# Will this change to a Trainium2 kernel pass its check?

The kernel runs 3 model parts in a row (olmo, olmoed, whisper) on the 8 cores of one Trainium2 chip. It is written with Tile and Bass and kept as a source tree under src/, which a build step joins into one file. The check builds it, runs it in the instruction-level simulator with the race detector on, and compares the outputs with a reference. The source before the change passes.

## The change

~~~diff
--- a/src/common/arena.py
+++ b/src/common/arena.py
@@ -52,4 +52,6 @@
         return self.arena.bank(self.names.get(at, at), shape, dtype, name)
     def next(self, shape, dtype=F32):
         return self.arena.bank(next(self.turn), shape, dtype)
+    def take_turns(self, turn):
+        self.turn = cycle(turn)
 
--- a/src/olmo/attention.py
+++ b/src/olmo/attention.py
@@ -15,8 +15,7 @@
 def scale_keys(k, i):
     kh = k.tile(f"kh{i}", [P, CW], area="attn")
     src = k.turned["k", i][:].rearrange("p n e -> p (n e)")
-    eng = (k.nc.vector, k.nc.gpsimd)[i]
-    eng.tensor_scalar(out=kh[:], in0=src, scalar1=k.rsc[i][:, 1:2], scalar2=SM_SCALE, op0=ALU.mult, op1=ALU.mult)
+    k.nc.vector.tensor_scalar(out=kh[:], in0=src, scalar1=k.rsc[i][:, 1:2], scalar2=SM_SCALE, op0=ALU.mult, op1=ALU.mult)
     return kh
 def heads_T(k, src, dst, i, bank, copy):
     ps = k.bank(4 * i + bank, [P, H, P], BF, "ht")
--- a/src/olmo/stages.py
+++ b/src/olmo/stages.py
@@ -1,7 +1,7 @@
 from src.common.handover import rows_to_all
 from src.common.isa import F32, P
 from src.common.order import Fill
-from src.common.products import copies, keep_warm, keep_warm_in
+from src.common.products import copies, keep_warm
 from src.common.rope import spread_angles
 from src.olmo.attention import (
     exps, heads_T, maxima, open_scores, probabilities, probs_T, qk_scales, scale_keys, scale_queries, scores, send_mix, softmax_tiles,
@@ -79,8 +79,8 @@
     k.stream(k.gu_loads[4:], behind=k.ex.let_go(k.ys[0][0:1, 0:1]), depth=DEPTH)
     qk_scales(k, 1)
     kh, qh = scale_keys(k, 1), scale_queries(k, 1)
+    x_part(k, 0)
     open_scores(k, 1)
-    x_part(k, 0)
     heads_T(k, kh, k.kT, 1, 3, dve)
     heads_T(k, qh, k.qT, 1, 0, act)
     scores(k, 1)
@@ -88,7 +88,6 @@
     for h in range(H):
         maxima(k, 1, h)
         exps(k, 1, h)
-    keep_warm_in(k, 4, k.x2ps[0, 0][:])
     for h in range(H):
         probabilities(k, 1, h)
     probs_T(k, 1)
@@ -135,12 +134,16 @@
     norm_and_add(k, 0, 2, k.tile("rows0", [P, CW])[:])
     rows_to_all(k, k.rows0[:], next_x)
     sent = k.ex.let_go(k.rows0[0:1, 0:1])
-    gate_up(k, 1, range(7, 14))
+    gate_up(k, 1, range(7, 11))
+    for t in range(11, 14):
+        k.fill.add(gate_up, k, 1, (t,))
+    k.fill.add(second_hidden, k)
+    down_units(k, 1, (6, 7), copies(k, "ADAD"))
+    return sent
+def second_hidden(k):
     k.nc.scalar.preload_act_table_set("silu_and_others")
     finish_hidden(k, 1, range(14, KT))
     k.nc.scalar.preload_act_table_set("natural_log_exp_and_others")
-    down_units(k, 1, (6, 7), copies(k, "ADAD"))
-    return sent
 def last_rows(k):
     k.ex.arrive("part1")
     own_sums(k, 1, 5)
--- a/src/olmoed/plan.py
+++ b/src/olmoed/plan.py
@@ -23,7 +23,8 @@
     "late": Span("rest", 26, 12.75, over=("out", "over_b")),
     "cols": Span("rest", 38.75, 1),
 }
-TURN = (0, 1, 2, 3, 4)
+TURN = (0, 1, 2, 3)
+TURN_LATER = (2, 3, 4, 0, 1)
 BANK = {"warm": 5, "sums0": 6, "sums1": 7}
 def receive(k, before):
     k.st_every = before.ssq_all[0]
--- a/src/olmoed/stages.py
+++ b/src/olmoed/stages.py
@@ -7,6 +7,7 @@
 from src.olmoed.constants import own_tokens, spread_expert_gain, spread_gates, spread_input_gain
 from src.olmoed.experts import exchange_hidden, gate_up_half, gather_tokens, hidden, token_rms
 from src.olmoed.loads import down_loads, expert_loads
+from src.olmoed.plan import TURN_LATER
 from src.olmoed.outproj import send_partial_rows, send_residual_rows
 from src.olmoed.qkv import input_rms, project, transpose_x
 from src.olmoed.routing import assign_slots, count_tokens, slot_scales, slots_on_partitions
@@ -24,26 +25,29 @@
     for i, w in enumerate((k.w_q, k.w_k)):
         project(k, k.ps_qk[i][:], w)
         row_sum(k, i)
-    sent = send_row_sums(k)
-    k.stream(expert_loads(k), behind=sent)
+    sent, loads = send_row_sums(k), expert_loads(k)
+    k.stream(loads[:6], behind=sent)
     for i in range(2):
         turn_heads(k, i)
     project(k, k.ps_v[:], k.w_v)
     value_rows(k)
+    k.fill.emit(3)
+    raw_scores(k)
     k.fill.emit(1)
-    raw_scores(k)
-    k.fill.emit(3)
+    k.banks.take_turns(TURN_LATER)
+    k.stream(loads[6:])
     norm_factors(k)
     k.fill.emit(3)
     attend(k)
 def partial_rows(k):
     send_partial_rows(k)
-    k.fill.drain()
+    k.fill.emit(3)
     spread_gates(k)
     spread_expert_gain(k)
     assign_slots(k)
     slots_on_partitions(k)
     count_tokens(k)
+    k.fill.drain()
 def finished_rows(k):
     send_residual_rows(k)
 def experts(k):
--- a/src/schedule.py
+++ b/src/schedule.py
@@ -29,11 +29,12 @@
         olmoed_constants(olmoed)
         olmoed.stream([olmoed_loads.small_load(olmoed)])
         olmo_stages.hidden(olmo)
+        loads = olmoed_loads.attention_loads(olmoed)
+        olmoed.stream(loads[:2])
         sent = olmo_stages.first_sums(olmo)
-        loads = olmoed_loads.attention_loads(olmoed)
-        olmoed.stream(loads[:2], behind=sent)
+        olmoed.stream(loads[2:4], behind=sent)
         sent = olmo_stages.first_rows(olmo, olmoed.x)
-        olmoed.stream(loads[2:], behind=sent)
+        olmoed.stream(loads[4:], behind=sent)
         olmoed.fill = olmo.fill
         olmoed_plan.receive(olmoed, olmo)
         olmoed_stages.prepare(olmoed)
~~~

## Review

The diff reorders bank turns, fill steps and load streams in src/olmoed/stages.py. Which fill steps, bank turns and stream calls surround the changed hunk in that file, and in what order do they stand before the change?

~~~text
$ cat -n src/olmoed/stages.py | sed -n '1,75p'
1	from src.common.isa import F32
2	from src.common.products import keep_warm
3	from src.olmoed.attention import (
4	    attend, norm_factors, raw_scores, rotation_tables, row_sum, send_row_sums, turn_heads, value_rows,
5	)
6	from src.olmoed.config import DC, F, T
7	from src.olmoed.constants import own_tokens, spread_expert_gain, spread_gates, spread_input_gain
8	from src.olmoed.experts import exchange_hidden, gate_up_half, gather_tokens, hidden, token_rms
9	from src.olmoed.loads import down_loads, expert_loads
10	from src.olmoed.outproj import send_partial_rows, send_residual_rows
11	from src.olmoed.qkv import input_rms, project, transpose_x
12	from src.olmoed.routing import assign_slots, count_tokens, slot_scales, slots_on_partitions
13	WAIT_UP = 8
14	def prepare(k):
15	    own_tokens(k)
16	    spread_input_gain(k)
17	    rotation_tables(k)
18	    k.tile("st", [T, 2], F32, "early")
19	    k.maps("qk")
20	def attention(k):
21	    transpose_x(k)
22	    input_rms(k)
23	    k.ps_qk, k.ps_v = [k.turn([T, DC]) for _ in range(2)], k.turn([T, DC])
24	    for i, w in enumerate((k.w_q, k.w_k)):
25	        project(k, k.ps_qk[i][:], w)
26	        row_sum(k, i)
27	    sent = send_row_sums(k)
28	    k.stream(expert_loads(k), behind=sent)
29	    for i in range(2):
30	        turn_heads(k, i)
31	    project(k, k.ps_v[:], k.w_v)
32	    value_rows(k)
33	    k.fill.emit(1)
34	    raw_scores(k)
35	    k.fill.emit(3)
36	    norm_factors(k)
37	    k.fill.emit(3)
38	    attend(k)
39	def partial_rows(k):
40	    send_partial_rows(k)
41	    k.fill.drain()
42	    spread_gates(k)
43	    spread_expert_gain(k)
44	    assign_slots(k)
45	    slots_on_partitions(k)
46	    count_tokens(k)
47	def finished_rows(k):
48	    send_residual_rows(k)
49	def experts(k):
50	    keep_warm(k, 10, "warm")
51	    gather_tokens(k)
52	    token_rms(k)
53	    k.ps_g, k.ps_u = k.turn([128, F]), k.turn([128, F])
54	    k.ps_last = [k.turn([128, F // 2]) for _ in range(2)]
55	    gate_up_half(k, 0)
56	    k.stream(down_loads(k))
57	    slot_scales(k)
58	    gate_up_half(k, 1, wait=WAIT_UP)
59	    hidden(k)
60	    exchange_hidden(k)
61	    keep_warm(k, 46, "warm")
~~~

Lines 23 to 41 of src/olmoed/stages.py show ps_qk and ps_v taken by k.turn, then fill emits of 1, 3 and 3 steps, and a drain. The diff changes the turn. Which lines take a bank by turn or by name, and which lines emit fill?

~~~text
$ grep -rnE '\.turn\(|TURN|\.next\(|\.bank\(|banks|fill\b|Fill|BANK|psum_names|def receive' src
src/olmoed/stages.py:23:    k.ps_qk, k.ps_v = [k.turn([T, DC]) for _ in range(2)], k.turn([T, DC])
src/olmoed/stages.py:33:    k.fill.emit(1)
src/olmoed/stages.py:35:    k.fill.emit(3)
src/olmoed/stages.py:37:    k.fill.emit(3)
src/olmoed/stages.py:41:    k.fill.drain()
src/olmoed/stages.py:53:    k.ps_g, k.ps_u = k.turn([128, F]), k.turn([128, F])
src/olmoed/stages.py:54:    k.ps_last = [k.turn([128, F // 2]) for _ in range(2)]
src/olmoed/down.py:7:    ps_y = [k.bank(f"sums{n}", [T, HALF], name="ps_y") for n in range(2)]
src/olmoed/down.py:14:        ps = k.turn([128, DT])
src/olmoed/down.py:24:    ps = k.turn([128, DT])
src/olmoed/down.py:41:    transposed(k, rows[s], k.turn([128, 4, 128], BF)[s], blocks, nc.vector.tensor_copy)
src/olmoed/down.py:43:    ps = k.turn([128, 4, T])
src/olmoed/experts.py:12:    banks = [k.turn([128, 4, 128]) for _ in range(4)]
src/olmoed/experts.py:16:                mm = gathered(k, n, i, k.take[:], banks[n][:, i])
src/olmoed/experts.py:20:            out = k.nc.vector.tensor_tensor(out=k.hT[n][:], in0=banks[n][:], in1=gain, op=ALU.mult)
src/olmoed/experts.py:21:            p.signal("emptied", out, [k.hT[n], banks[n], *([k.x2_tile, k.take, k.gm] if n == 3 else ())])
src/olmoed/experts.py:57:        transposed(k, k.hidT[:, 2 * n : 2 * n + 2], k.turn([128, 2, 128], BF), [hid[:, 256 * n + i : 256 * (n + 1) : 2] for i in range(2)], copy)
src/olmoed/routing.py:8:    ps = k.turn([T, n])
src/olmoed/routing.py:21:    transposed(k, put[:], k.turn([128, TEAM, T], BF), blocks, k.nc.vector.tensor_copy)
src/olmoed/routing.py:28:    ps = k.turn([1, 8 * X])
src/olmoed/routing.py:38:    ps = k.turn([128, XC + 1])
src/olmoed/overflow.py:23:    ps = k.bank("sums0", [T, DT], name="ps_y")
src/olmoed/overflow.py:41:        ps, ks = k.turn([128, 4, T]), slice(4 * n, 4 * n + 4)
src/olmoed/overflow.py:56:        ps = k.turn([T, F])
src/olmoed/overflow.py:68:    transposed(k, hidT[:], k.turn([128, 4, T], BF), [hid[:, i::4] for i in range(4)], nc.vector.tensor_copy)
src/olmoed/constants.py:14:    selector(g, k.tile("statsel", [2 * CORES, 2], F32, "const")[:], 2, fill=1.0 / D)
src/olmoed/constants.py:22:    ps = k.turn([128, 4, 4])
src/olmoed/constants.py:26:    ps = k.turn([128, 8, 2])
src/olmoed/constants.py:30:    ps = k.turn([T, X])
src/olmoed/plan.py:26:TURN = (0, 1, 2, 3, 4)
src/olmoed/plan.py:27:BANK = {"warm": 5, "sums0": 6, "sums1": 7}
src/olmoed/plan.py:28:def receive(k, before):
src/olmoed/outproj.py:7:    column_blocks(k, part, 512, "DADA", lambda n: k.turn([T, 512]), product)
src/olmoed/outproj.py:13:    column_blocks(k, rows, 512, "DADA", lambda n: k.turn([TR * STEP, 512]), product)
src/olmoed/attention.py:8:TURNS = [T, 2 * HL, HALF]
src/olmoed/attention.py:10:    ps = [k.turn([T, DC]) for _ in range(2)]
src/olmoed/attention.py:11:    spread_angles(k, k.turn([T, 1, 2, HALF]), "early")
src/olmoed/attention.py:12:    k.table = [[k.tile(f"g{m}{i}", TURNS, F32, "early") for m in "cs"] for i in range(2)]
src/olmoed/attention.py:19:    ps, mine = k.turn([2, T]), k.tile("st_mine", [2, T], F32, "early")
src/olmoed/attention.py:22:    tmp = [k.tile(f"rot_{m}", TURNS, F32, "junk", at=n) for n, m in enumerate("ab")]
(146 lines in all)
~~~

The capped list shows many turn users in src/olmoed and the tables at src/olmoed/plan.py lines 26 to 28; it did not show where fill is filled. The third hunk names src/olmo/stages.py. In what order do first_sums, first_rows and gate_up stand there?

~~~text
$ cat -n src/olmo/stages.py | sed -n '70,149p'
70	    send_mix(k, 0)
71	    query_or_key(k, "k", 1, range(13, KT))
72	    send_statistics(k, 1)
73	    k.stream(k.gu_loads[2:4], behind=k.ex.let_go(k.mixT[0][0:1, 0, 0:1]), depth=DEPTH)
74	    values(k, 1)
75	def output_projection(k):
76	    act, dve = copies(k, "AD")
77	    k.x2T = [k.tile(f"x2T{i}", [P, KT, P], area="over", at=4 * i) for i in range(NT)]
78	    o_project(k, 0)
79	    k.stream(k.gu_loads[4:], behind=k.ex.let_go(k.ys[0][0:1, 0:1]), depth=DEPTH)
80	    qk_scales(k, 1)
81	    kh, qh = scale_keys(k, 1), scale_queries(k, 1)
82	    open_scores(k, 1)
83	    x_part(k, 0)
84	    heads_T(k, kh, k.kT, 1, 3, dve)
85	    heads_T(k, qh, k.qT, 1, 0, act)
86	    scores(k, 1)
87	    softmax_tiles(k, 1)
88	    for h in range(H):
89	        maxima(k, 1, h)
90	        exps(k, 1, h)
91	    keep_warm_in(k, 4, k.x2ps[0, 0][:])
92	    for h in range(H):
93	        probabilities(k, 1, h)
94	    probs_T(k, 1)
95	    send_mix(k, 1)
96	    k.stream(k.down_loads, depth=DEPTH)
97	    late_constants(k)
98	def hidden(k):
99	    y_norm(k, 0)
100	    y_part(k, 0)
101	    gate_up_open(k, 0)
102	    gate_up(k, 0, range(0, 9))
103	    o_project(k, 1)
104	    load_own_rows(k)
105	    gate_up(k, 0, range(9, 11))
106	    x_part(k, 1)
107	    gate_up(k, 0, range(11, 14))
108	    k.nc.scalar.preload_act_table_set("silu_and_others")
109	    finish_hidden(k, 0, range(14, KT))
110	    k.nc.scalar.preload_act_table_set("natural_log_exp_and_others")
111	    for i in range(NT):
112	        k.ex.send(k.y_own[i][:], k.ys[i][:], "part0", rearrange="R (S t) c -> S (t R) c")
113	def first_sums(k):
114	    k.tile("late", [P, 4, CW], F32, area="over", at=24)
115	    k.part = [[k.tile(f"part{i}_{n}", [P, 512], area="over", at=12 + 4 * i + n) for n in range(4)] for i in range(NT)]
116	    down = down_by_arrival(k, 0, (0, 1, 2, 3), copies(k, "ADAD"))
117	    for _ in range(2):
118	        next(down)
119	    y_norm(k, 1)
120	    y_part(k, 1)
121	    gate_up_open(k, 1)
122	    gate_up(k, 1, (0,))
123	    next(down)
124	    gate_up(k, 1, (1,))
125	    next(down)
126	    next(down)
127	    k.ex.arrive("part0")
128	    return k.ex.let_go(*(t[0:1, 0:1] for t in k.part[0]))
129	def first_rows(k, next_x):
130	    gate_up(k, 1, range(2, 6))
131	    square_rows(k, fold_partials(k, 0, 1), 0)
132	    own_sums(k, 0, 0)
133	    own_rows(k, 0)
134	    gate_up(k, 1, (6,))
135	    norm_and_add(k, 0, 2, k.tile("rows0", [P, CW])[:])
136	    rows_to_all(k, k.rows0[:], next_x)
137	    sent = k.ex.let_go(k.rows0[0:1, 0:1])
138	    gate_up(k, 1, range(7, 14))
139	    k.nc.scalar.preload_act_table_set("silu_and_others")
140	    finish_hidden(k, 1, range(14, KT))
141	    k.nc.scalar.preload_act_table_set("natural_log_exp_and_others")
142	    down_units(k, 1, (6, 7), copies(k, "ADAD"))
143	    return sent
144	def last_rows(k):
145	    k.ex.arrive("part1")
146	    own_sums(k, 1, 5)
147	    own_rows(k, 1)
148	    square_rows(k, fold_partials(k, 1, 5), 1)
149	    norm_and_add(k, 1, 5, k.out_all[:, 0, :])
~~~

The capped list pointed to TURN, BANK and receive at lines 26 to 28 of src/olmoed/plan.py, a file the diff changes. Which memory areas does the second kernel place over which, which bank numbers do the names hold, and what does receive take from the kernel before?

~~~text
$ cat -n src/olmoed/plan.py | sed -n '1,60p'
1	from src.common.arena import Span
2	from src.common.exchange import Phase
3	from src.common.isa import CORES
4	from src.olmo.plan import flat
5	from src.olmoed.config import DT, F, T, TEAM
6	AREAS = {
7	    "gu0": Span("low"),
8	    "attn": Span("high"),
9	    "gu1": Span("mid", 0, 64, over=("attn",)),
10	    "const": Span("const", 5.75, 2.25),
11	    "early": Span("low", 0, 16, over=("gu0",)),
12	    "xT": Span("turn", 0, 4),
13	    "junk": Span("turn", 12, 4),
14	    "rows": Span("turn", 20, 4),
15	    "hidden": Span("turn", 0, 12, over=("xT",)),
16	    "over_a": Span("turn", 12, over=("junk", "rows")),
17	    "over_c": Span("turn", 0, 12, over=("xT", "hidden")),
18	    "tail": Span("turn", 12, over=("junk", "rows", "over_a")),
19	    "x": Span("rest", 0, 4),
20	    "slots": Span("rest", 22.5, 3.5),
21	    "out": Span("rest", 26, 4),
22	    "over_b": Span("rest", 26, 12.75, over=("out",)),
23	    "late": Span("rest", 26, 12.75, over=("out", "over_b")),
24	    "cols": Span("rest", 38.75, 1),
25	}
26	TURN = (0, 1, 2, 3, 4)
27	BANK = {"warm": 5, "sums0": 6, "sums1": 7}
28	def receive(k, before):
29	    k.st_every = before.ssq_all[0]
30	    k.parts, k.x2, k.x2_tile = flat(before.y_all1), flat(before.mix_all0), before.mix_all0
31	    k.hid_all = k.parts.rearrange("p (r f) -> p r f", r=TEAM)
32	OVERFLOW = Phase("over_c", {"over_every": ([128, CORES, F],)}, sets=("over",))
33	SUMS = Phase("hidden", {"halves": ([T, CORES, DT],)}, sets=("y",))
~~~

src/olmo/stages.py lines 138 to 143 show the gate_up tail, finish_hidden and down_units, but the fill length is not in them; src/olmoed/plan.py lines 7 to 11 place early over gu0, and gu1 over attn. Which lines define Fill and the stream and area classes?

~~~text
$ grep -rnE 'class |def (down|gate_up|finish_hidden|x_part|open_scores|add|emit|drain|stream|let_go|keep_warm|own_sums|attention_loads|expert_loads|y_part|fold_part|square_rows|o_project|maps|turn)|^AREAS|fill\.add' src
src/olmoed/down.py:5:def down(k):
src/olmoed/down.py:53:def add_tokens(k, ps_y, r, dn):
src/olmoed/down.py:55:def add_to(k, ps_y, lhsT, rhs, start=False, stop=False):
src/olmoed/experts.py:29:def gate_up_half(k, c, wait=0):
src/olmoed/plan.py:6:AREAS = {
src/olmoed/attention.py:21:def turn_heads(k, i):
src/olmoed/loads.py:20:def gate_up_loads(k, c, names, experts=range(XC)):
src/olmoed/loads.py:32:def down_loads(k):
src/olmoed/loads.py:54:def attention_loads(k):
src/olmoed/loads.py:56:def expert_loads(k):
src/whisper/cross_kv.py:7:class CrossKV:
src/whisper/cross_kv.py:15:            self.fill.add(unit[what[0]], int(what[1]), int(what[2:] or 0))
src/whisper/plan.py:5:AREAS = {
src/whisper/loads.py:38:def down_loads(k):
src/common/products.py:28:def keep_warm(k, n, bank, cols=512):
src/common/products.py:33:def keep_warm_in(k, n, ps):
src/common/handover.py:6:def add_halves(k, halves, x):
src/common/place.py:9:class Side:
src/common/arena.py:8:class Span(NamedTuple):
src/common/arena.py:21:class Area:
src/common/arena.py:39:class Arena:
src/common/arena.py:48:class Banks:
src/common/route.py:7:class Peer(NamedTuple):
src/common/route.py:11:class Core:
src/common/stream.py:4:class Load:
src/common/stream.py:18:class Stream:
src/common/order.py:2:class Pipeline:
src/common/order.py:21:class Fill:
src/common/order.py:24:    def add(self, fn, *args):
src/common/order.py:26:    def emit(self, n):
src/common/order.py:30:    def drain(self):
src/common/constants.py:16:class Constants:
src/common/exchange.py:8:class Phase(NamedTuple):
src/common/exchange.py:15:class Exchange:
src/common/exchange.py:49:    def let_go(self, *places):
src/common/program.py:6:class Program:
src/common/program.py:12:class Layer:
src/common/program.py:29:    def maps(self, *names):
src/common/program.py:34:    def turn(self, shape, dtype=F32):
src/build.py:43:class Module:
(58 lines in all)
~~~

The list was cut before src/olmo, but showed Fill at src/common/order.py line 21. Fill in src/olmo/stages.py receives gate_up steps in the diff. Within src/olmo, which tiles and PSUM banks are used?

~~~text
$ grep -rnE 'def (down|gate_up|finish_hidden|x_part|open_scores|fold_part|square_rows|own_)|bank\(|fill|area=|gu_acts|Span\(|x2ps|BANK|keep_warm|streamed|wait=' src/olmo
src/olmo/stages.py:4:from src.common.products import copies, keep_warm, keep_warm_in
src/olmo/stages.py:21:    k.fill = Fill()
src/olmo/stages.py:26:    k.tile("xT", [P, KT, T], area="xT")
src/olmo/stages.py:28:    k.tile("qT", [P, H, T], area="attn")
src/olmo/stages.py:29:    k.tile("kT", [P, H, T], area="attn")
src/olmo/stages.py:31:    k.maps("qkv", "rsc", "sm", "sc", "pr", "pn", "pts", "mixT", "x2ps", "yn", "ys", "gu", "hT", "fs", "own_ss")
src/olmo/stages.py:35:    keep_warm(k, 10, 7)
src/olmo/stages.py:37:    keep_warm(k, 5, 7)
src/olmo/stages.py:39:    spread_angles(k, k.bank(3, [P, NT, 2, 64], F32, "ang"), "rows")
src/olmo/stages.py:77:    k.x2T = [k.tile(f"x2T{i}", [P, KT, P], area="over", at=4 * i) for i in range(NT)]
src/olmo/stages.py:91:    keep_warm_in(k, 4, k.x2ps[0, 0][:])
src/olmo/stages.py:114:    k.tile("late", [P, 4, CW], F32, area="over", at=24)
src/olmo/stages.py:115:    k.part = [[k.tile(f"part{i}_{n}", [P, 512], area="over", at=12 + 4 * i + n) for n in range(4)] for i in range(NT)]
src/olmo/final.py:4:def fold_partials(k, i, bank):
src/olmo/final.py:5:    ps = k.bank(bank, [P, CW], F32, "fo")
src/olmo/final.py:10:def square_rows(k, y, i):
src/olmo/final.py:16:    tot = k.bank(bank, [P, 1], F32, "ft")
src/olmo/constants.py:7:    g.memset(k.tile("rep8", [8, P], area="const")[:], 0.0)
src/olmo/constants.py:13:    select(g, k.blk[:], [[-8, 16], [0, 8]], 1, keep=ALU.is_ge, fill=0.0)
src/olmo/constants.py:14:    select(g, k.blk[:], [[8, 16], [0, 8]], -1, base=7, keep=ALU.is_ge, fill=0.0)
src/olmo/constants.py:15:    g.memset(k.tile("fold", [P, P + 8], area="const")[:], 0.0)
src/olmo/constants.py:21:        ps = k.bank(bank + n, [P, 2 - n, CW], F32, "gb")
src/olmo/constants.py:26:    ps = k.bank(bank, [P, CW], F32, "gm")
src/olmo/plan.py:6:    "gate_up": Span("low"),
src/olmo/plan.py:7:    "attn": Span("mid", 0, 12),
src/olmo/plan.py:8:    "down": Span("mid", over=("attn",)),
src/olmo/plan.py:9:    "x": Span("high", 0, 8),
src/olmo/plan.py:10:    "xT": Span("high", 8, 8),
src/olmo/plan.py:11:    "rope": Span("high", 16, 14),
src/olmo/plan.py:12:    "rows": Span("high", 30, 2),
src/olmo/plan.py:13:    "over": Span("turn"),
src/olmo/plan.py:14:    "const": Span("const", 4.5, 1.25),
src/olmo/plan.py:15:    "recv": Span("rest", 4, 18.5),
src/olmo/plan.py:16:    "small": Span("rest", 30),
src/olmo/plan.py:18:GU_BANKS = ((0, 1, 2, 3), (4, 5, 6, 7))
src/olmo/attention.py:7:    ps, rsc = k.bank(4 * i, [P, 2], F32, "tot"), k.tile(f"rsc{i}", [P, 2], F32)
src/olmo/attention.py:12:    qh = k.tile(f"qh{i}", [P, CW], area="attn")
src/olmo/attention.py:16:    kh = k.tile(f"kh{i}", [P, CW], area="attn")
src/olmo/attention.py:22:    ps = k.bank(4 * i + bank, [P, H, P], BF, "ht")
src/olmo/attention.py:24:def open_scores(k, i):
(80 lines in all)
~~~

GU_BANKS at src/olmo/plan.py line 18 gives banks 4 to 7 in its second group, and gate_up lies in low as early and gu0 do. The definitions of gate_up and down_units were cut off. Which lines of src/olmo use GU_BANKS, and where are the gate_up weights, the down tiles and the loads for them set?

~~~text
$ grep -rnE 'GU_BANKS|def (gate_up|down|finish_hidden|x_part|values|attention_loads|expert_loads|stream|take|bank)|gu_loads|down_loads|fill\.(add|emit|drain)|let_go\(|\"(gate_up|down|low|early|gu0|gu1)\"|signal\(' src/olmo
src/olmo/stages.py:48:    k.stream([*k.value_loads, *o_loads(k), *k.gu_loads[:2]], behind=sent, depth=DEPTH)
src/olmo/stages.py:73:    k.stream(k.gu_loads[2:4], behind=k.ex.let_go(k.mixT[0][0:1, 0, 0:1]), depth=DEPTH)
src/olmo/stages.py:79:    k.stream(k.gu_loads[4:], behind=k.ex.let_go(k.ys[0][0:1, 0:1]), depth=DEPTH)
src/olmo/stages.py:96:    k.stream(k.down_loads, depth=DEPTH)
src/olmo/stages.py:128:    return k.ex.let_go(*(t[0:1, 0:1] for t in k.part[0]))
src/olmo/stages.py:137:    sent = k.ex.let_go(k.rows0[0:1, 0:1])
src/olmo/plan.py:6:    "gate_up": Span("low"),
src/olmo/plan.py:8:    "down": Span("mid", over=("attn",)),
src/olmo/plan.py:18:GU_BANKS = ((0, 1, 2, 3), (4, 5, 6, 7))
src/olmo/ffn.py:5:from src.olmo.plan import GU_BANKS
src/olmo/ffn.py:6:def gate_up_open(k, i):
src/olmo/ffn.py:7:    k.gu[i] = [k.bank(b, [P, 2, 2, P], F32, f"gu{i}") for b in GU_BANKS[i]]
src/olmo/ffn.py:9:def gate_up(k, i, ts):
src/olmo/ffn.py:14:def gate_up_step(k, i, j, t, m):
src/olmo/ffn.py:20:def finish_hidden(k, i, ts):
src/olmo/ffn.py:32:            p.signal("summed", mm, [*weights, k.x2T[i]] if last else ())
src/olmo/ffn.py:36:            p.signal("gated", nc.scalar.activation(sg[b % 2][:], ps[:, 0], AF.Silu))
src/olmo/ffn.py:39:            p.signal("ready", out, [k.hT[i][b], ps, *(sg if last else ())])
src/olmo/ffn.py:41:def down_sum(k, ps, i, n, ms):
src/olmo/ffn.py:45:def down_copy(k, ps, i, n, copy):
src/olmo/ffn.py:48:def down_by_arrival(k, i, banks, copies):
src/olmo/ffn.py:57:def down_units(k, i, banks, copies):
src/olmo/ffn.py:67:            k.fill.add(half, n, h)
src/olmo/loads.py:28:    k.wgu, k.wgu_tile, k.gu_loads = {}, {}, []
src/olmo/loads.py:33:            t = k.tile(f"w{'gu'[j]}{lo}", [P, hi - lo, 2, F], area="gate_up")
src/olmo/loads.py:35:            k.gu_loads.append(Load(*parts, piece=2048))
src/olmo/loads.py:38:    k.wd = [k.tile(f"wd{q}", [P, 2, D], area="down") for q in range(4)]
src/olmo/loads.py:40:    k.down_loads = [Load(*((t, t[:, j], src[:, 2 * q + j, :]) for j in range(2)), piece=2048) for q, t in enumerate(k.wd)]
src/olmo/qkv.py:36:def values(k, i, ts=range(KT)):
src/olmo/oproj.py:23:def x_part(k, i):
~~~

The grep placed gate_up, finish_hidden, down_units and their fill.add at src/olmo/ffn.py lines 6 to 67, with weights w in area gate_up. In that file, how many steps does down_units queue, which banks do the halves use, and when does finish_hidden free the weights and k.x2T?

~~~text
$ cat -n src/olmo/ffn.py | sed -n '1,72p'
1	from src.common.isa import AF, ALU, F32, P
2	from src.common.order import Pipeline
3	from src.common.products import contract
4	from src.olmo.config import FT, KT
5	from src.olmo.plan import GU_BANKS
6	def gate_up_open(k, i):
7	    k.gu[i] = [k.bank(b, [P, 2, 2, P], F32, f"gu{i}") for b in GU_BANKS[i]]
8	    k.gu_fresh |= {(i, b) for b in range(FT // 2)}
9	def gate_up(k, i, ts):
10	    for t in ts:
11	        for m in range(FT):
12	            for j in range(2):
13	                gate_up_step(k, i, j, t, m)
14	def gate_up_step(k, i, j, t, m):
15	    b, h = divmod(m, 2)
16	    fresh = (i, b) in k.gu_fresh
17	    k.gu_fresh.discard((i, b))
18	    weight, out = k.wgu[j, t // 2][:, t % 2, m * P : (m + 1) * P], k.gu[i][b][:, j, h]
19	    return k.nc.tensor.matmul(out, weight, k.x2T[i][:, t], start=fresh, stop=t == KT - 1, skip_group_check=True)
20	def finish_hidden(k, i, ts):
21	    nc = k.nc
22	    k.hT[i] = [k.tile(f"hT{i}_{b}", [P, 2, P], area="over", at=8 + 2 * i + b / 2) for b in range(FT // 2)]
23	    sg = [k.tile(f"sg{j}", [P, 2, P], F32) for j in range(2)]
24	    weights = list({id(w): w for w in (k.wgu_tile[j, t // 2] for t in ts for j in range(2))}.values())
25	    with Pipeline(k, f"gu{i}", "summed", "gated", "ready") as p:
26	        for b, ps in enumerate(k.gu[i]):
27	            last = b == FT // 2 - 1
28	            for h in range(2):
29	                for t in ts:
30	                    for j in range(2):
31	                        mm = gate_up_step(k, i, j, t, 2 * b + h)
32	            p.signal("summed", mm, [*weights, k.x2T[i]] if last else ())
33	            p.wait(nc.scalar, "summed")
34	            if b >= 2:
35	                p.wait(nc.scalar, "ready", b - 1)
36	            p.signal("gated", nc.scalar.activation(sg[b % 2][:], ps[:, 0], AF.Silu))
37	            p.wait(nc.vector, "gated")
38	            out = nc.vector.tensor_tensor(out=k.hT[i][b][:], in0=ps[:, 1], in1=sg[b % 2][:], op=ALU.mult)
39	            p.signal("ready", out, [k.hT[i][b], ps, *(sg if last else ())])
40	        p.wait(nc.gpsimd, "summed", 1)
41	def down_sum(k, ps, i, n, ms):
42	    hidden = lambda m: k.hT[i][m // 2][:, m % 2]
43	    weight = lambda m: k.wd[m // 2][:, m % 2, 512 * n : 512 * (n + 1)]
44	    contract(k, ps[:], hidden, weight, ms, ms[0] == 0, ms[-1] == FT - 1)
45	def down_copy(k, ps, i, n, copy):
46	    copy(k.part[i][n][:], ps[:])
47	    k.ex.send(k.part_all[i][:, 512 * n : 512 * (n + 1)], k.part[i][n][:], f"part{i}", rearrange="R (S t) f -> S (R t) f")
48	def down_by_arrival(k, i, banks, copies):
49	    ps = [k.bank(b, [P, 512], F32, "dn") for b in banks]
50	    for q in range(FT // 2):
51	        for n in range(4):
52	            down_sum(k, ps[n], i, n, range(2 * q, 2 * q + 2))
53	        yield
54	    for n in range(4):
55	        down_copy(k, ps[n], i, n, copies[n])
56	    yield
57	def down_units(k, i, banks, copies):
58	    def half(n, h):
59	        k.fill.flush()
60	        if h == 0:
61	            k.dn = k.bank(banks[n % 2], [P, 512], F32, "dn")
62	        down_sum(k, k.dn, i, n, range(4 * h, 4 * h + 4))
63	        if h == 1:
64	            k.fill.later(down_copy, k, k.dn, i, n, copies[n])
65	    for n in range(4):
66	        for h in range(2):
67	            k.fill.add(half, n, h)
~~~

src/olmo/ffn.py lines 57 to 67 queue 8 halves on two banks, and lines 24 to 32 signal the weights of t 14 and 15 and k.x2T. The changed order builds expert_loads before the queued gate_up steps. In src/olmoed/loads.py, does expert_loads create tiles at once, in which areas, and which loads are numbered below 6?

~~~text
$ cat -n src/olmoed/loads.py | sed -n '1,64p'
1	from src.common.rope import angle_load
2	from src.common.stream import Load, as_row
3	from src.olmoed.config import D, DC, DT, F, HL, KT, X, XC, XT
4	def small_load(k):
5	    ins = k.ins
6	    k.maps("w", "wd")
7	    k.tile("g_a_rows", [16, 4, 8, 4], area="rows")
8	    k.tile("gate_rows", [16, 8, X], area="rows")
9	    k.tile("g_m_rows", [16, 8, 8, 2], area="rows")
10	    k.tile("gqk_row", [1, 2, DC], area="rows")
11	    return Load(
12	        (k.g_a_rows, ins["g_a"].rearrange("(b a j f) -> a b j f", b=4, a=16, j=8)),
13	        *angle_load(k, "rows", 1).parts,
14	        (k.gate_rows, ins["gates"].rearrange("(a j) f -> a j f", a=16)),
15	        *((k.gqk_row, k.gqk_row[:, i], as_row(ins[g])) for i, g in enumerate(("g_qn", "g_kn"))),
16	        (k.g_m_rows, ins["g_m"].rearrange("(n a j f) -> a n j f", n=8, a=16, j=8)),
17	    )
18	def blocks(t, src):
19	    return Load(*((t, t[:, b], block) for b, block in enumerate(src)))
20	def gate_up_loads(k, c, names, experts=range(XC)):
21	    loads = []
22	    for n in names:
23	        for e in experts:
24	            at = 8 * e + 32 * (n == "w_up")
25	            src = k.ins[n][e].rearrange("(c i p j) f -> c i p j f", c=2, i=4, j=2)
26	            for h in range(2):
27	                t = k.tile(f"{n}{e}_{c}{h}", [128, 2, 2, F], area=f"gu{c}", at=at + 4 * h)
28	                loads.append(blocks(t, [src[c, 2 * h + i] for i in range(2)]))
29	                for i in range(2):
30	                    k.w[n, e, c, 2 * h + i] = t[:, i]
31	    return loads
32	def down_loads(k):
33	    loads = []
34	    for x in range(XT):
35	        src = k.ins["w_down"][x].rearrange("(h p j) f -> h p j f", h=2, j=2)
36	        for hs in [(0, 1)] if x < XT - 1 else [(0,), (1,)]:
37	            t = k.tile(f"wd{x}_{hs[0]}", [128, len(hs), 2, DT], area="gu0", at=4 * x + 2 * hs[0])
38	            loads.append(blocks(t, [src[h] for h in hs]))
39	            for h in hs:
40	                for j in range(2):
41	                    k.wd[x, 2 * h + j] = t[:, h - hs[0], j]
42	    return loads
43	def head_loads(k, name):
44	    src, w, loads = k.ins[name].rearrange("(b p i) n -> b p i n", b=4, i=4), [], []
45	    for h in range(2):
46	        t = k.tile(f"{name}_{h}", [128, 2, 4, DC], area="attn")
47	        loads.append(blocks(t, [src[2 * h + b] for b in range(2)]))
48	        w += [t[:, b, i] for b in range(2) for i in range(4)]
49	    setattr(k, name, w)
50	    return loads
51	def out_loads(k):
52	    k.w_o = [k.tile(f"w_o{h}", [128, D], area="attn") for h in range(HL)]
53	    return [Load((t, k.ins["w_o"][128 * h : 128 * h + 128, :]), piece=2048) for h, t in enumerate(k.w_o)]
54	def attention_loads(k):
55	    return [x for n in ("w_q", "w_k", "w_v") for x in head_loads(k, n)] + out_loads(k)
56	def expert_loads(k):
57	    return gate_up_loads(k, 0, ("w_gate",), (2, 3)) + gate_up_loads(k, 0, ("w_up",))
58	def late_expert_loads(k):
59	    return gate_up_loads(k, 0, ("w_gate",), (0, 1)) + gate_up_loads(k, 1, ("w_gate", "w_up"))
~~~

expert_loads creates its tiles at once: w_gate of experts 2 and 3 at 16 to 32, then w_up at 32 to 64 of gu0; the first 6 loads end at 40. Queued gate_up steps run after that creation. In src/common/arena.py, how is a tile or a bank created?

~~~text
$ cat -n src/common/arena.py | sed -n '1,60p'
1	from itertools import combinations, cycle
2	from typing import NamedTuple
3	from concourse import mybir
4	from src.common.isa import BF, F32, PSUM
5	KIB = 1024
6	ZONES = {"low": (0, 64), "mid": (64, 32), "high": (96, 32), "turn": (128, 32), "const": (160, 8), "rest": (168, 39.75)}
7	BANK_BYTES = 2048
8	class Span(NamedTuple):
9	    zone: str
10	    lo: float = 0
11	    size: float | None = None
12	    over: tuple = ()
13	    def range(self):
14	        start, whole = ZONES[self.zone]
15	        first = int((start + self.lo) * KIB)
16	        return first, first + int((whole - self.lo if self.size is None else self.size) * KIB)
17	def check_areas(layer, spans):
18	    for m, n in combinations(spans, 2):
19	        (a, b), (c, d) = spans[m].range(), spans[n].range()
20	        assert b <= c or d <= a or m in spans[n].over or n in spans[m].over, f"{layer}: areas {m} and {n} share bytes"
21	class Area:
22	    def __init__(self, pool, name, span):
23	        self.pool, self.name, self.places = pool, name, {}
24	        self.lo, self.hi = span.range()
25	        self.next = self.lo
26	    def tile(self, name, shape, dtype=BF, at=None):
27	        size = mybir.dt.size(dtype)
28	        for n in shape[1:]:
29	            size *= n
30	        size = -(-size // 32) * 32
31	        if at is not None:
32	            offset = self.lo + int(at * KIB)
33	        else:
34	            offset, room = self.places.setdefault(name, (self.next, size))
35	            assert size <= room, f"{name}: the first tile of this name was smaller"
36	            self.next = max(self.next, offset + room)
37	        assert self.lo <= offset and offset + size <= self.hi, f"{name}: area {self.name} is {offset + size - self.hi} bytes too small"
38	        return self.pool.tile(shape, dtype, name=name, tag=f"{name}_{offset}", offset=offset)
39	class Arena:
40	    def __init__(self, tc, stack):
41	        self.sbuf = stack.enter_context(tc.tile_pool(name="arena", bufs=1))
42	        self.psum = stack.enter_context(tc.tile_pool(name="banks", bufs=1, space=PSUM))
43	    def areas(self, layer, spans):
44	        check_areas(layer, spans)
45	        return {name: Area(self.sbuf, f"{layer}.{name}", span) for name, span in spans.items()}
46	    def bank(self, i, shape, dtype=F32, name="ps"):
47	        return self.psum.tile(shape, dtype, name=f"{name}_b{i}", tag=f"{name}_b{i}", offset=BANK_BYTES * i)
48	class Banks:
49	    def __init__(self, arena, names, turn):
50	        self.arena, self.names, self.turn = arena, names, cycle(turn)
51	    def tile(self, at, shape, dtype=F32, name="ps"):
52	        return self.arena.bank(self.names.get(at, at), shape, dtype, name)
53	    def next(self, shape, dtype=F32):
54	        return self.arena.bank(next(self.turn), shape, dtype)
~~~

Areas check spans and tile sizes; tiles and banks come from a pool at a fixed offset, so src/common/arena.py did not show release rules. Earlier output pointed to src/olmoed/attention.py for turns. Which turns do rotation_tables, row sums, turn_heads, value_rows, raw_scores and attend take, and until which reader is each bank live?

~~~text
$ cat -n src/olmoed/attention.py | sed -n '1,76p'
1	from src.common.isa import AF, ALU, BF, F32
2	from src.common.constants import NEG
3	from src.common.norms import inv_rms, send_sums, sum_squares
4	from src.common.products import row_on_all, transposed
5	from src.common.rope import HALF, rotate, spread_angles, tables
6	from src.common.softmax import exponents, normalize
7	from src.olmoed.config import DC, EPS, HD, HL, SCORE_SCALE, T
8	TURNS = [T, 2 * HL, HALF]
9	def rotation_tables(k):
10	    ps = [k.turn([T, DC]) for _ in range(2)]
11	    spread_angles(k, k.turn([T, 1, 2, HALF]), "early")
12	    k.table = [[k.tile(f"g{m}{i}", TURNS, F32, "early") for m in "cs"] for i in range(2)]
13	    for i, gain in enumerate(ps):
14	        row_on_all(k, gain[:], k.gqk_row[:, i])
15	        tables(k.nc.vector, gain[:], k.angles[:, 0], k.table[i])
16	def row_sum(k, i):
17	    sum_squares(k, k.st[:, i : i + 1], k.ps_qk[i][:], k.tile(f"st_junk{i}", [T, DC], F32, "early")[:], k.rstd[:])
18	def send_row_sums(k):
19	    ps, mine = k.turn([2, T]), k.tile("st_mine", [2, T], F32, "early")
20	    return send_sums(k, ps[:], mine[:], k.st[:], k.st_every[:], "sums")
21	def turn_heads(k, i):
22	    tmp = [k.tile(f"rot_{m}", TURNS, F32, "junk", at=n) for n, m in enumerate("ab")]
23	    k.qk[i] = k.tile(f"qk{i}", TURNS, area="early")
24	    rotate(k, k.qk[i], k.ps_qk[i][:], k.table[i], tmp, k.rstd[:])
25	def value_rows(k):
26	    k.tile("v", [T, HL, HD], area="early")
27	    k.nc.scalar.activation(out=k.v[:].rearrange("p h e -> p (h e)"), in_=k.ps_v[:], func=AF.Copy, scale=k.rstd[:])
28	def raw_scores(k):
29	    qkT, heads = k.tile("qkT", [HD, 2 * HL, T], area="early"), [k.qk[i][:, 2 * h : 2 * h + 2] for i in range(2) for h in range(HL)]
30	    blocks = [h.rearrange("p w e -> p (w e)") for h in heads]
31	    transposed(k, qkT[:], k.turn([HD, 2 * HL, T], BF), blocks, k.nc.vector.tensor_copy)
32	    k.ps_s = k.turn([T, HL, T])
33	    for h in range(HL):
34	        k.nc.tensor.matmul(k.ps_s[:, h], lhsT=qkT[:, h], rhs=qkT[:, HL + h], start=True, stop=True)
35	def norm_factors(k):
36	    ps = k.turn([T, T + 1])
37	    k.nc.tensor.matmul(ps[:, 0:T], lhsT=k.all_k[:], rhs=k.st_every[:], start=True, stop=True)
38	    k.nc.tensor.matmul(ps[:, T : T + 1], lhsT=k.st_every[:], rhs=k.statsel[:, 0:1], start=True, stop=True)
39	    inv_rms(k, k.tile("rn", [T, T + 1], F32, "early")[:], ps[:], EPS)
40	def attend(k):
41	    v = k.nc.vector
42	    s, p = k.tile("s", [T, HL, T], F32, "early"), k.tile("p", [T, HL, T], area="early")
43	    top, total = (k.tile(n, [T, HL], F32, "early") for n in ("top", "total"))
44	    for h in range(HL):
45	        at = slice(h, h + 1)
46	        v.scalar_tensor_tensor(out=s[:, h], in0=k.ps_s[:, h], scalar=k.rn[:, T : T + 1], in1=k.rn[:, 0:T], op0=ALU.mult, op1=ALU.mult)
47	        v.tensor_tensor_reduce(
48	            out=s[:, h], in0=s[:, h], in1=k.c.causal[:], scale=SCORE_SCALE, scalar=4 * NEG, op0=ALU.add, op1=ALU.max, accum_out=top[:, at]
49	        )
50	        v.tensor_scalar(out=top[:, at], in0=top[:, at], scalar1=-1.0, scalar2=None, op0=ALU.mult)
51	        exponents(k, s[:, h], s[:, h], top[:, at], total[:, at])
52	    for h in range(HL):
53	        normalize(k, p[:, h], s[:, h], total[:, h : h + 1], total[:, h : h + 1], v)
54	    pT = k.tile("pT", [T, HL, T], area="early")
55	    transposed(k, pT[:], k.turn([T, HL, T], BF), [p[:, h] for h in range(HL)], v.tensor_copy)
56	    ps = k.turn([HD, HL, T])
57	    for h in range(HL):
58	        k.nc.tensor.matmul(ps[:, h], lhsT=k.v[:, h], rhs=pT[:, h], start=True, stop=True)
59	    k.nc.scalar.copy(out=k.tile("mixT", [HD, HL, T], area="early")[:], in_=ps[:])
~~~

src/olmoed/attention.py lines 32 and 46 keep ps_s live across norm_factors, whose bank at line 36 becomes the first of TURN_LATER, bank 2. Lines 10, 11, 19, 31 take turns before it. From the import of src.olmoed.qkv in stages.py: how many turns do transpose_x and input_rms take, and is ps_s in bank 2?

~~~text
$ cat -n src/olmoed/qkv.py | sed -n '1,50p'
1	from src.common.isa import ALU, BF, F32, bcast_mid
2	from src.common.norms import inv_rms, sum_squares
3	from src.common.products import contract, transposes
4	from src.olmoed.config import D, EPS, KT, T
5	def transpose_x(k):
6	    k.tile("xT", [128, KT, T], area="xT")
7	    for q in range(4):
8	        ps, ks = k.turn([128, 4, T], BF), slice(4 * q, 4 * q + 4)
9	        transposes(k, ps, [k.x[:, 512 * q + j : 512 * (q + 1) : 4] for j in range(4)])
10	        k.nc.vector.tensor_tensor(out=k.xT[:, ks], in0=ps[:], in1=bcast_mid(k.ga[:, ks], T), op=ALU.mult)
11	def input_rms(k):
12	    k.tile("rstd", [T, 1], F32, "slots")
13	    sum_squares(k, k.rstd[:], k.x[:], k.tile("sq_junk", [T, D], area="junk")[:])
14	    inv_rms(k, k.rstd[:], k.rstd[:], EPS, 1.0 / D)
15	def project(k, out, w):
16	    contract(k, out, lambda i: k.xT[:, i], lambda i: w[i], range(KT))
~~~

transpose_x takes four turns and the printed input_rms lines take none. If prepare takes four (constants.py line 22 likely the gain, then three for rotation), ps_s is turn index 13, bank 1 of four, not bank 2. Release of overlapping tiles, Fill.emit past its end, and the layout of the gate_up tiles stay unread. Does the changed kernel pass?

## Verdict

1. The change queues gate_up for t 11 to 13 and second_hidden before the eight down halves (ffn.py 57-67), splits the expert loads and changes the bank turn.
2. Banks: gu1 keeps banks 4 to 7 (olmo/plan.py 18). TURN now stays in 0 to 3. emit(3) and emit(1) issue all four new steps before take_turns, so bank 4 comes after second_hidden.
3. ps_s: likely four turns in prepare, four in transpose_x, then ps_qk, ps_v, sums and qkT put ps_s at index 13, bank 1. norm_factors takes 2, attend takes 3 and 4. Bank 1 is untouched while line 46 reads it.
4. Weights: loads[:6] cover 16 to 40 KiB of low, early covers 0 to 16. The t 11 to 15 weights likely lie at 40 to 64, if src/olmo/loads.py 33 places one pair per tile; its ranges were not read. loads[6:] are issued after second_hidden.
5. expert_loads creates its tiles before those reads; whether creation or first write takes over bytes is open, the weightiest risk, weighed as likely harmless.
6. SBUF turn zone: hT1 at 10 to 12 and x2T1 at 4 to 8 miss xT 0 to 4 and junk 12 to 16.
7. Twelve steps against emits of 3+1+3+3: the drain after count_tokens takes the last two, so no emit asks for more steps than are queued. The moved x_part, the removed keep_warm_in, the one-engine scale_keys and the earlier attention loads likely keep Tile's ordering; open_scores was not read.

Forecast: passes.

## The check

~~~text
tile_stack_olmo_olmoed_whisper.py: 49 modules, 2281 lines
Relative error of output 0 in the simulator: 4.606e-03
Relative error of output 1 in the simulator: 5.824e-03
Relative error of output 2 in the simulator: 6.945e-03
1 passed
~~~

## What the pass rests on

The changed kernel passed, with errors of at most 6.945e-03. That output did not show whether creating a tile, or its first write, takes over overlapping bytes. TURN keeps bank 4 for the gu1 sums of the queued gate_up steps. Where does the Tile source speak of overlap and of released tiles?

~~~text
$ grep -rnE 'overlap|potentially conflicting|after (it was |being )?released|released tile|tile slot|implicit.*release|release.*overlap' lib/concourse
(library or docs, not printed)
~~~

The grep in lib/concourse pointed to interval helpers at tile_rust.pyi lines 941 and 1104 and to simulator code, and did not show how a tile's bytes change hands. The same stub file may describe releases in other words. Which of its lines speak of release, slots, lifetimes or fixed offsets of pool tiles?

~~~text
$ grep -rnE '[Rr]elease|slot|lifetime|offset|deadlock' lib/concourse/tile_rust.pyi
(library or docs, not printed)
~~~

The pages in docs may tell the same in prose. Which pages describe when a pool tile at an offset is allocated, last used and released, and what happens where two tiles with different tags share bytes?

~~~text
$ grep -rnE 'last use|last access|tile slot|offset=|share.*bytes|released (when|by|at|after)|release.*(last|tile)' docs
(library or docs, not printed)
~~~

The stub lines name releases, slots and an offset argument but give no rule for shared bytes; the docs grep pointed to docs/trainium-docs/programming-models/02-tile.md lines 48 to 65, on tiles placed by offset, where the wait is put at a tile's first write. What does the first write of a newer tile wait for there, when it shares bytes with an older tile?

~~~text
$ cat -n docs/trainium-docs/programming-models/02-tile.md | sed -n '44,70p'
(library or docs, not printed)
~~~

Line 48 of 02-tile.md answers it: for tiles placed by offset, a first write waits for the last use of tiles written earlier on its bytes. It does not speak of a use issued later; if that counts too, transpose_x with bank 4 back in TURN would wait for the queued gu1 steps. Does src keep the issued order of instructions, so that this wait cannot be met?

~~~text
$ grep -rnE 'manual_schedule|TileContext|priority|in_order|schedule=|tile_critical|reuse_waits' src
src/main.py:23:        with tc.manual_schedule():
src/common/stream.py:25:        with self.tc.tile_critical(name=name, done=done) as section:
src/common/order.py:6:        self.section = k.tc.tile_critical(name=name, done=self.done)
~~~

src/main.py line 23 opens tc.manual_schedule, so instructions likely keep the issued order. The choice to test is bank 4 being left out of TURN, in src/olmoed/plan.py, until take_turns. Does the kernel still build when the fifth turn, the first one in transpose_x, gets bank 4?

TURN = (0, 1, 2, 3) keeps bank 4 away from olmoed until the queued gate_up steps and second_hidden are issued; GU_BANKS holds the unfinished gu1 sums in banks 4 to 7. With the old five banks, likely the first transposes of transpose_x write bank 4. Their first write must wait for the last use of gu1 there, which second_hidden issues later on the tensor, scalar and vector engines. Under manual_schedule the later matmuls stand behind that transpose, so the build should find a cycle of waits.

~~~diff
--- a/src/olmoed/plan.py
+++ b/src/olmoed/plan.py
@@ -23,7 +23,7 @@
     "late": Span("rest", 26, 12.75, over=("out", "over_b")),
     "cols": Span("rest", 38.75, 1),
 }
-TURN = (0, 1, 2, 3)
+TURN = (0, 1, 2, 3, 4)
 TURN_LATER = (2, 3, 4, 0, 1)
 BANK = {"warm": 5, "sums0": 6, "sums1": 7}
 def receive(k, before):
~~~

Likely a deadlock at the build: Tile's scheduler should report a deadlock on a tile slot or release, with a transpose into bank 4 waiting for the release of the gu1 tile in bank 4; no core should run.

~~~text
tile_stack_olmo_olmoed_whisper.py: 49 modules, 2281 lines
E   concourse.bass_interp.DeadlockException: Deadlock detected!
E   Tile ps_b4_1623 (needed by I-1624, InstMatmult from src/common/products.py:16) is waiting for a slot of tag 'ps_b4' (without tag= or offset=, a tile's tag is its name) of pool 'banks' (bufs=1); live tiles on the bytes of that tag's free slots: gu1_b4_1322.
E   If tiles on the same bytes must be live at the same time, give one of them other bytes, for example with offset= or a larger ring window.
Core 0 deadlocked waiting for tile slot ps_b4_1623 (space=PSUM, bytes=262144, tag=Some("ps_b4_banks_98")) in I-1624
(cores stuck: [0]; every core's waits and its program are in check.log)
1 failed
~~~

## Why

In the changed kernel, src/olmo/stages.py queues gate_up for t 11 to 13 and second_hidden, so the gu1 sums in banks 4 to 7 (GU_BANKS) are unfinished when attention in src/olmoed/stages.py begins. TURN in src/olmoed/plan.py leaves out bank 4; emit(3) and emit(1) issue those four steps before take_turns admits it. The second run changed only TURN, putting bank 4 back, and the build deadlocked: tile ps_b4_1623, needed by a matmul from src/common/products.py:16, waited for a slot while gu1_b4_1322 was live. No run isolates the split of the expert loads or the moved drain. In these runs, bank 4 held when olmoed took it after all gu1 steps had been issued, and failed when olmoed took it while some were still queued.

Read before the verdict: src/olmoed/stages.py:1-75, src/olmo/stages.py:70-149, src/olmoed/plan.py:1-60, src/olmo/ffn.py:1-72, src/olmoed/loads.py:1-64, src/common/arena.py:1-60, src/olmoed/attention.py:1-76, src/olmoed/qkv.py:1-50.
